# Will this change to a Trainium2 kernel pass its check?

The kernel runs 3 model parts in a row (gemma1b, dsv2, olmo1) on the 8 cores of one Trainium2 chip. It is written with Tile and Bass and kept as a source tree under src/, which a build step joins into one file. The check builds it, runs it in the instruction-level simulator with the race detector on, and compares the outputs with a reference. The source before the change passes.

## The change

~~~diff
--- a/src/common/ffn.py
+++ b/src/common/ffn.py
@@ -1,5 +1,5 @@
 from src.common.consts import ALU
-def lift(nc, s, banks, tiles, depth, gate, up, moving, act_fn, act, hidden, columns, split=0):
+def lift(nc, s, banks, tiles, depth, gate, up, moving, act_fn, act, hidden, columns, split=0, root=None):
     pe, sc, dve = s.pe, s.act, s.dve
     ring, counts, fulls = 3 if split else len(banks), [], {}
     def products(bank, at, w, m, ks):
@@ -22,15 +22,31 @@
                 nc.tensor.wait_ge(dve.sem, counts[i - ring])
             products(bank, 0, gate, m, range(depth))
             fulls[i] = pe.up(products(bank, 256, up, m, range(depth)))
-        nc.scalar.wait_ge(pe.sem, fulls[i])
-        if i >= ring:
-            nc.scalar.wait_ge(dve.sem, counts[i - ring])
-        lit = sc.up(nc.scalar.activation(act(i % ring)[:rows, :columns], bank[:rows, :columns], act_fn))
+        into, got = act(i % ring)[:rows, :columns], bank[:rows, :columns]
+        if root is not None:
+            nc.vector.wait_ge(pe.sem, fulls[i])
+            if i >= ring:
+                nc.vector.wait_ge(dve.sem, counts[i - ring])
+            nc.scalar.wait_ge(dve.sem, dve.up(times_root(nc, into, got, root)))
+        else:
+            nc.scalar.wait_ge(pe.sem, fulls[i])
+            if i >= ring:
+                nc.scalar.wait_ge(dve.sem, counts[i - ring])
+        lit = sc.up(nc.scalar.activation(into, got if root is None else into, act_fn))
         nc.vector.wait_ge(sc.sem, lit)
         counts.append(dve.up(nc.vector.tensor_tensor(hidden(m), act(i % ring)[:rows, :columns], second[:rows, at : at + columns], ALU.mult)))
         if i + ring >= len(tiles) and (not split or len(tiles) <= ring):
             s.free(dve, counts[-1], bank, *[second] * bool(wide))
     return counts
+def times_root(nc, out, gates, root):
+    rows, cores = out.shape[0], root.shape[1]
+    root = root[:rows]
+    if len(out.shape) == 2:
+        split = lambda ap: ap.rearrange("p (c t) -> p c t", c=cores)
+    else:
+        split = lambda ap: ap.rearrange("p i (c t) -> p i c t", c=cores)
+        root = root.unsqueeze(1).to_broadcast([rows, out.shape[1], *root.shape[1:]])
+    return nc.vector.tensor_tensor(split(out), split(gates), root, ALU.mult)
 def lift_waiting(nc, s, tiles, depth, gate, up, moving, place, columns):
     for i in tiles:
         bank, at = place(i)
@@ -38,17 +54,26 @@
             for k in range(depth):
                 last = nc.tensor.matmul(bank[: w(i, k).shape[-1], first : first + columns], w(i, k), moving(k), start=k == 0, stop=k == depth - 1)
     return s.pe.up(last)
-def leave_waiting(nc, s, groups, columns, act_fn, act, hidden):
-    ring, counts = act.shape[1], []
+def leave_waiting(nc, s, groups, columns, act_fn, act, hidden, root):
+    ring, dve, lit, counts = act.shape[1], s.dve, [], []
+    def views(j):
+        bank, tiles, rows = groups[j]
+        got = bank[:rows, : 2 * columns * len(tiles)].rearrange("p (i w c) -> p i w c", i=len(tiles), w=2)
+        return act[:rows, j % ring, : columns * len(tiles)].rearrange("p (i c) -> p i c", i=len(tiles)), got
+    def ready(j):
+        into, got = views(j)
+        if j >= ring:
+            nc.vector.wait_ge(dve.sem, counts[j - ring])
+        nc.scalar.wait_ge(dve.sem, dve.up(times_root(nc, into, got[:, :, 0, :], root)))
+        lit.append(s.act.up(nc.scalar.activation(into, into, act_fn)))
+    ready(0)
     for j, (bank, tiles, rows) in enumerate(groups):
-        n = len(tiles)
-        got = bank[:rows, : 2 * columns * n].rearrange("p (i w c) -> p i w c", i=n, w=2)
-        lit = act[:rows, j % ring, : columns * n].rearrange("p (i c) -> p i c", i=n)
-        if j >= ring:
-            nc.scalar.wait_ge(s.dve.sem, counts[j - ring])
-        nc.vector.wait_ge(s.act.sem, s.act.up(nc.scalar.activation(lit, got[:, :, 0, :], act_fn)))
-        counts.append(s.dve.up(nc.vector.tensor_tensor(hidden(tiles)[:rows], lit, got[:, :, 1, :], ALU.mult)))
-        s.free(s.dve, counts[-1], bank)
+        if j + 1 < len(groups):
+            ready(j + 1)
+        into, got = views(j)
+        nc.vector.wait_ge(s.act.sem, lit[j])
+        counts.append(dve.up(nc.vector.tensor_tensor(hidden(tiles)[:rows], into, got[:, :, 1, :], ALU.mult)))
+        s.free(dve, counts[-1], bank)
 def lower(nc, s, banks, outs, depth, down, hidden, ready, out, columns, view, halves=None, between=None, beside=None, sent=()):
     pe, sc, dve = s.pe, s.act, s.dve
     ring, freed, last_of = len(banks), [], {}
--- a/src/gemma1b/attn_out.py
+++ b/src/gemma1b/attn_out.py
@@ -1,12 +1,14 @@
-from src.common.consts import ALU, GELU, gain
+from src.common.consts import ALU, EPS, GELU, gain
 from src.common import norms
 from src.gemma1b.config import FIRST, HEADS, OWN, SPLIT, TILES, TURN
 def run(env, m):
     nc, lanes, c, b = env.nc, env.lanes, env.c, env.banks
-    uses = [m.ysums0, m.ysums1, c.ident, m.sq, m.xg, m.rs, m.rs2, m.t, m.xt, m.x1, m.x1b, m.h2, m.h2c, c.ones, c.gain, c.eps, *b[4:8]]
+    uses = [m.ysums0, m.ysums1, c.ident, m.sq, m.xg, m.rs, m.root, m.eps2, m.t, m.xt, m.xtg, m.ygg, m.gg, m.x1, m.x1b, m.h2, m.h2c, c.ones, c.gain, c.eps, *b[4:8]]
     with lanes.section("gemma.attn_out", uses) as s:
         s.warm()
         pe, act, dve = s.pe, s.act, s.dve
+        both = dve.up(nc.vector.tensor_tensor(m.gg[:], gain(c, "gemma1b_g_a2"), gain(c, "gemma1b_g_m"), ALU.mult))
+        xtg = dve.up(nc.vector.tensor_tensor(m.xtg[:], m.xt[:], norms.over_tokens(gain(c, "gemma1b_g_m"), OWN), ALU.mult))
         place = b[6][:, : OWN * TILES].rearrange("p (s n t) -> p s n t", s=2, n=TILES)
         for a, z, sums in ((0, SPLIT, m.ysums0), (SPLIT, TILES, m.ysums1)):
             for i in range(2):
@@ -20,28 +22,31 @@
         nc.tensor.wait_ge(act.sem, sq)
         total = pe.up(norms.total(nc, c.ones, b[7][:, :OWN], lambda k: m.sq[:, k, :], TILES))
         nc.vector.wait_ge(act.sem, sq)
-        gains = gain(c, "gemma1b_g_a2").unsqueeze(2).unsqueeze(3).to_broadcast([128, TILES, 2, TURN])
-        yg = dve.up(nc.vector.tensor_tensor(halves(m.xg[:]), y, gains, ALU.mult))
+        nc.vector.wait_ge(dve.sem, xtg)
+        for out, gains in ((m.ygg, m.gg[:]), (m.xg, gain(c, "gemma1b_g_a2"))):
+            yg = dve.up(nc.vector.tensor_tensor(halves(out[:]), y, gains.unsqueeze(2).unsqueeze(3).to_broadcast([128, TILES, 2, TURN]), ALU.mult))
         root = norms.root(nc, s, m.rs[:], b[7][:, :OWN], c.eps[:, 0:1], (pe, total))
         nc.vector.wait_ge(act.sem, root)
         nc.vector.wait_ge(dve.sem, yg)
-        groups, roots, gained = (slice(0, FIRST), slice(FIRST, OWN)), [], []
-        for g, out in zip(groups, (m.x1, m.x1b)):
-            n = g.stop - g.start
-            t = dve.up(nc.vector.tensor_tensor(m.t[:, :, g], m.xg[:, :, g], norms.over_tiles(m.rs[:, g], TILES), ALU.mult))
-            nc.vector.wait_ge(dve.sem, t)
+        groups = slice(0, FIRST), slice(FIRST, OWN)
+        times = lambda ap, g: nc.vector.tensor_tensor(m.t[:, :, g], ap[:, :, g], norms.over_tiles(m.rs[:, g], TILES), ALU.mult)
+        for g, out in zip(groups, (m.h2, m.h2c)):
+            nc.vector.wait_ge(dve.sem, dve.up(times(m.ygg, g)))
+            sent = dve.up(nc.vector.tensor_tensor(out[:], m.xtg[:, :, g], m.t[:, :, g], ALU.add))
+            s.free(dve, sent, out)
+        for g, out, bank in zip(groups, (m.x1, m.x1b), (b[5], b[4])):
+            nc.vector.wait_ge(dve.sem, sent)
+            nc.vector.wait_ge(dve.sem, dve.up(times(m.xg, g)))
             x1 = dve.up(nc.vector.tensor_tensor(out[:], m.xt[:, :, g], m.t[:, :, g], ALU.add))
             nc.scalar.wait_ge(dve.sem, x1)
             sq = act.up(norms.squares(nc, m.sq[:, :, g], out[:]))
-            nc.vector.wait_ge(dve.sem, x1)
-            gained.append(dve.up(nc.vector.tensor_tensor(m.xg[:, :, g], out[:], norms.over_tokens(gain(c, "gemma1b_g_m"), n), ALU.mult)))
             nc.tensor.wait_ge(act.sem, sq)
-            total = pe.up(norms.total(nc, c.ones, b[5][:, g] if g.start == 0 else b[4][:, g], lambda k: m.sq[:, k, g], TILES))
-            roots.append(norms.root(nc, s, m.rs2[:, g], b[5][:, g] if g.start == 0 else b[4][:, g], c.eps[:, 0:1], (pe, total)))
+            total = pe.up(norms.total(nc, c.ones, bank[:, g], lambda k: m.sq[:, k, g], TILES))
+            root = norms.root(nc, s, m.root[:, g], bank[:, g], c.eps[:, 0:1], (pe, total))
+        s.free(act, root, m.root)
         nc.scalar.preload_act_table_set(GELU)
-        for i, out in enumerate((m.h2, m.h2c)):
-            nc.vector.wait_ge(act.sem, roots[i])
-            nc.vector.wait_ge(dve.sem, gained[i])
-            s.free(dve, dve.up(nc.vector.tensor_tensor(out[:], m.xg[:, :, groups[i]], norms.over_tiles(m.rs2[:, groups[i]], TILES), ALU.mult)), out)
-        s.tick(dve)
+        nc.vector.wait_ge(act.sem, root)
+        for g, bank in zip(groups, (b[5], b[4])):
+            dve.up(nc.vector.tensor_scalar(m.eps2[:, g], bank[:, g], EPS[0], EPS[0], ALU.add, ALU.mult))
+        s.tick(act)
 
--- a/src/gemma1b/ffn.py
+++ b/src/gemma1b/ffn.py
@@ -10,10 +10,10 @@
 def _weights(m):
     gate = lambda i, k: m.gate[:, k, AT[i] : AT[i] + ROWS[i]]
     return gate, lambda i, k: m.up0[:, k, AT[i] : AT[i] + ROWS[i]] if k < LATE else m.up1[:, k - LATE, AT[i] : AT[i] + ROWS[i]]
-def _lift(nc, s, m, banks, tiles, hid, moving, columns):
+def _lift(nc, s, m, banks, tiles, hid, moving, columns, root):
     return ffn.lift(
         nc, s, banks, tiles, TILES, *_weights(m), moving,
-        ACT.Gelu_apprx_tanh, lambda i: m.act[:, i, :], lambda i: hid[: ROWS[i], i, :], columns,
+        ACT.Gelu_apprx_tanh, lambda i: m.act[:, i, :], lambda i: hid[: ROWS[i], i, :], columns, root=root,
     )
 def _down(m):
     return lambda n, k: m.down0[: ROWS[k], k, 128 * n : 128 * n + 128] if n < SPLIT else m.down1[: ROWS[k], k, 128 * (n - SPLIT) : 128 * (n - SPLIT) + 128]
@@ -25,11 +25,11 @@
     )
 def first(env, m, more, late):
     nc, b = env.nc, env.banks
-    uses = [m.hall, m.gate, m.up0, m.up1, m.down0, m.down1, m.act, m.hida, m.parta0, m.parta1, *b[:7]]
+    uses = [m.hall, m.roots, m.gate, m.up0, m.up1, m.down0, m.down1, m.act, m.hida, m.parta0, m.parta1, *b[:7]]
     uses += {id(t): t for t in more}.values()
     with env.lanes.section("gemma.ffn", uses) as s:
         s.warm()
-        ready = _lift(nc, s, m, b[0:3], TILES_ROWS, m.hida, lambda k: m.hall[:, :, k, :], 8 * FIRST)
+        ready = _lift(nc, s, m, b[0:3], TILES_ROWS, m.hida, lambda k: m.hall[:, :, k, :], 8 * FIRST, m.roots[:, :, :FIRST])
         out = ffn.in_halves(SPLIT, m.parta0, m.parta1)
         _lower(nc, s, m, b[3:7], range(TILES), m.hida, out, ready, 8 * FIRST, (SPLIT, m.parta0, m.parta1), lambda i: late(s, i))
 def lift_waiting(env, m, *tiles):
@@ -39,8 +39,8 @@
         ffn.lift_waiting(env.nc, s, tiles, TILES, *_weights(m), lambda k: m.hallc[:, :, k, :], place.get, MORE)
 def leave_waiting(env, m):
     groups = [(env.banks[b], tiles, ROWS[tiles[-1]]) for b, tiles in WAIT.items()]
-    with env.lanes.section("gemma.leave", [m.act, m.hidb, *(bank for bank, _, _ in groups)]) as s:
-        ffn.leave_waiting(env.nc, s, groups, MORE, ACT.Gelu_apprx_tanh, m.act, lambda tiles: m.hidb[:, tiles[0] : tiles[-1] + 1, :])
+    with env.lanes.section("gemma.leave", [m.act, m.hidb, m.roots, *(bank for bank, _, _ in groups)]) as s:
+        ffn.leave_waiting(env.nc, s, groups, MORE, ACT.Gelu_apprx_tanh, m.act, lambda tiles: m.hidb[:, tiles[0] : tiles[-1] + 1, :], m.roots[:, :, FIRST:])
 def lower_waiting(env, m):
     banks = [env.banks[i] for i in LOWER_WAIT]
     work = lambda s: ffn.lower_waiting(env.nc, s, range(len(banks) * 4), len(ROWS), _down(m), lambda k: m.hidb[: ROWS[k], k, :], lambda n: (banks[n // 4], MORE * (n % 4)), MORE)
--- a/src/gemma1b/fold.py
+++ b/src/gemma1b/fold.py
@@ -22,10 +22,13 @@
     nc, c, bank = env.nc, env.c, env.banks[6 if second else 5]
     t, sq, yg = _view(m, second)
     x1 = m.x1b if second else m.x1
-    with env.lanes.section("gemma.folded", [m.fold, m.fsq, m.rs2, x1, out, c.ones, c.eps, bank]) as s:
+    eps2 = m.eps2[:, FIRST:] if second else m.eps2[:, :FIRST]
+    with env.lanes.section("gemma.folded", [m.fold, m.fsq, m.rs2, m.eps2, x1, out, c.ident, c.ones, bank]) as s:
         s.warm()
-        total = s.pe.up(norms.total(nc, c.ones, bank[:, :t], lambda k: sq[:, k, :], TILES))
-        root = norms.root(nc, s, m.rs2[:, :t], bank[:, :t], c.eps[:, 0:1], (s.pe, total))
+        nc.tensor.matmul(bank[:, :t], c.ident[:, :], eps2, start=True, stop=False)
+        for k in range(TILES):
+            last = nc.tensor.matmul(bank[:, :t], c.ones[:, :], sq[:, k, :], start=False, stop=k == TILES - 1)
+        root = norms.root(nc, s, m.rs2[:, :t], bank[:, :t], 0.0, (s.pe, s.pe.up(last)))
         nc.vector.wait_ge(s.act.sem, root)
         scaled = s.dve.up(nc.vector.tensor_tensor(yg, yg, norms.over_tiles(m.rs2[:, :t], TILES), ALU.mult))
         nc.vector.wait_ge(s.dve.sem, scaled)
--- a/src/gemma1b/plan.py
+++ b/src/gemma1b/plan.py
@@ -50,6 +50,12 @@
     "x1b": (CONST + 1920, [128, 9, 16], F32),
     "hall": (A + 32800, [128, 8, 9, 32], BF16),
     "hallc": (A + 37408, [128, 8, 9, 16], BF16),
+    "roots": (A + 13280, [128, 8, 48], F32),
+    "eps2": (A + 14816, [128, 48], BF16),
+    "root": (A + 14912, [128, 48], F32),
+    "xtg": (A + 20544, [128, 9, 48], F32),
+    "ygg": (A + 22272, [128, 9, 48], F32),
+    "gg": (A + 24000, [128, 9], F32),
     "act": (A, [128, 3, 256], F32),
     "hida": (A + 3072, [128, 7, 256], BF16),
     "hidb": (A + 52096, [128, 7, 128], BF16),
--- a/src/schedule.py
+++ b/src/schedule.py
@@ -58,7 +58,7 @@
     rows = g_entry.own_rows(env.ins, g, pid), g_entry.query_rows(env.ins, g, pid)
     stream.run(([rows[0]], setup.own_angles(env.ins, t, pid), [wv], [rows[1]], [wq], setup.query_angles(env.ins, env.c, t, pid)))
     setup.identity(nc, env.lanes, env.c, t)
-    with Round(tc, [g.kvall[:], g.ysums0[:], g.ysums1[:], g.hall[:], g.hallc[:]]) as r:
+    with Round(tc, [g.kvall[:], g.ysums0[:], g.ysums1[:], g.hall[:], g.hallc[:], g.roots[:]]) as r:
         g_entry.own(env, g, t)
         setup.fill_gains(nc, env.lanes, env.arena, env.c, t)
         setup.fill_own(nc, env.lanes, env.arena, env.c, t)
@@ -77,13 +77,14 @@
         g_mix.run(env, g)
         r.scatter(1, g.yhead0[:])
         r.scatter(2, g.yhead1[:])
-        stream.sent(env.lanes, arrived=[g.ysums0, g.ysums1])
+        stream.sent(env.lanes)
         stream.gate()
         stream.batch(lifts[2])
         g_attn_out.run(env, g)
         r.gather(3, g.h2[:])
+        stream.sent(env.lanes, [g.pause])
         r.gather(4, g.h2c[:])
-        stream.sent(env.lanes, arrived=[g.hall])
+        r.gather(5, g.root[:], "R p t -> S p R t")
         ffn.warm(env, env.banks[7], g.gate, 5)
         setup.fill_rest(nc, env.lanes, env.arena, env.c, t)
 def gemma_ffn(env, g, d):
~~~

## Review

The change places six new tiles and reuses region A, so the first question is which tiles lie in region A of the gemma plan and at what offsets.

~~~text
$ cat -n src/gemma1b/plan.py | sed -n '1,80p'
1	from src.common.arena import BF16, CONST, F32, WEIGHT as W, WORK as A
2	TABLE = {
3	    "wk0": (W, [128, 4, 256], BF16),
4	    "wk1": (W + 2048, [128, 5, 256], BF16),
5	    "wv": (W + 4608, [128, 9, 256], BF16),
6	    "wq": (W + 9216, [128, 9, 256], BF16),
7	    "wo": (W + 13824, [128, 2, 1152], BF16),
8	    "gate": (W + 22080, [128, 9, 864], BF16),
9	    "up0": (W + 37632, [128, 4, 864], BF16),
10	    "up1": (W + 44544, [128, 5, 864], BF16),
11	    "down0": (W + 53184, [128, 7, 640], BF16),
12	    "down1": (W + 62144, [128, 7, 512], BF16),
13	    "xo": (A, [128, 1152], BF16),
14	    "xt": (A + 2304, [128, 9, 48], F32),
15	    "sq": (A + 4032, [128, 9, 48], BF16),
16	    "xg": (A + 4896, [128, 9, 48], F32),
17	    "rs": (A + 49600, [128, 48], F32),
18	    "kprod": (A + 6624, [128, 4, 48], F32),
19	    "ksq": (A + 7392, [128, 2, 48], BF16),
20	    "krs": (A + 7584, [128, 48], F32),
21	    "kvo": (A + 7776, [128, 4, 48], BF16),
22	    "kvall": (A + 8160, [128, 8, 4, 48], BF16),
23	    "xgo": (A + 11232, [128, 9, 48], BF16),
24	    "xq": (W + 69312, [128, 2, 1152], BF16),
25	    "sqq": (W + 73920, [128, 9, 192], BF16),
26	    "xgq": (A + 20544, [128, 9, 192], BF16),
27	    "vt": (A + 47008, [128, 2, 384], BF16),
28	    "v": (A + 43168, [128, 3, 256], BF16),
29	    "qprod": (A + 15168, [128, 4, 192], F32),
30	    "qsq": (A + 18240, [128, 2, 192], BF16),
31	    "rq": (A + 19008, [128, 2], F32),
32	    "rs2": (A + 19072, [128, 48], F32),
33	    "pause": (W + 79744, [128, 1024], BF16),
34	    "qt": (A + 19776, [128, 2, 192], BF16),
35	    "sm": (A + 20544, [128, 2, 384], F32),
36	    "p": (A + 23616, [128, 2, 384], BF16),
37	    "qraw": (A + 25920, [128, 2, 192], F32),
38	    "kraw": (A + 27456, [128, 2, 48], F32),
39	    "pt": (A + 28224, [128, 3, 192], BF16),
40	    "st": (A + 29376, [128, 16], F32),
41	    "mix": (A + 29440, [128, 2, 192], BF16),
42	    "yhead0": (A + 15168, [128, 8, 5, 24], BF16),
43	    "yhead1": (A + 17088, [128, 8, 4, 24], BF16),
44	    "ysums0": (A + 49792, [128, 8, 5, 24], BF16),
45	    "ysums1": (A + 51712, [128, 8, 4, 24], BF16),
46	    "t": (A + 30208, [128, 9, 48], F32),
47	    "h2": (A + 31936, [128, 9, 32], BF16),
48	    "h2c": (A + 32512, [128, 9, 16], BF16),
49	    "x1": (A + 45280, [128, 9, 32], F32),
50	    "x1b": (CONST + 1920, [128, 9, 16], F32),
51	    "hall": (A + 32800, [128, 8, 9, 32], BF16),
52	    "hallc": (A + 37408, [128, 8, 9, 16], BF16),
53	    "act": (A, [128, 3, 256], F32),
54	    "hida": (A + 3072, [128, 7, 256], BF16),
55	    "hidb": (A + 52096, [128, 7, 128], BF16),
56	    "parta0": (A + 6912, [128, 8, 5, 32], BF16),
57	    "parta1": (A + 9472, [128, 8, 4, 32], BF16),
58	    "partb": (A, [128, 8, 9, 16], BF16),
59	    "sumsa0": (A + 20544, [128, 8, 5, 32], BF16),
60	    "sumsa1": (A + 23104, [128, 8, 4, 32], BF16),
61	    "sumsb": (A + 49792, [128, 8, 9, 16], BF16),
62	    "fold": (A + 11520, [128, 9, 32], F32),
63	    "fsq": (A + 12672, [128, 9, 32], BF16),
64	    "nat": (A + 20736, [128, 1152], BF16),
65	}
~~~

Of the schedule only the hunks of the diff have been printed. The change drops arrived lists, adds a pause and gather 5, the sixth send of the round, so the question is what order the rounds, scatters, gathers and stream calls follow in schedule.py up to line 80.

~~~text
$ cat -n src/schedule.py | sed -n '1,80p'
1	import src.dsv2.attn_out as d_attn_out
2	import src.dsv2.ffn as d_ffn
3	import src.dsv2.fold as d_fold
4	import src.dsv2.keys as d_keys
5	import src.dsv2.latent as d_latent
6	import src.dsv2.layer as d_layer
7	import src.dsv2.mix as d_mix
8	import src.dsv2.output as d_output
9	import src.dsv2.plan as d_plan
10	import src.dsv2.queries as d_queries
11	import src.dsv2.scores as d_scores
12	import src.gemma1b.attn_out as g_attn_out
13	import src.gemma1b.entry as g_entry
14	import src.gemma1b.ffn as g_ffn
15	import src.gemma1b.fold as g_fold
16	import src.gemma1b.keys as g_keys
17	import src.gemma1b.layer as g_layer
18	import src.gemma1b.mix as g_mix
19	import src.gemma1b.output as g_output
20	import src.gemma1b.plan as g_plan
21	import src.gemma1b.queries as g_queries
22	import src.gemma1b.scores as g_scores
23	import src.olmo1.cache as o_cache
24	import src.olmo1.entry as o_entry
25	import src.olmo1.layer as o_layer
26	import src.olmo1.mix as o_mix
27	import src.olmo1.output as o_output
28	import src.olmo1.plan as o_plan
29	import src.olmo1.scores as o_scores
30	import src.olmo1.token as o_token
31	from src.common import ffn, setup
32	from src.common.consts import GELU, LOG_EXP, SILU
33	from src.common.env import Env
34	from src.common.exchange import Round, on_rank0
35	from src.dsv2.config import FOLDED, GEMMA_TILES, OWN, SPLIT
36	def run(tc, ins, outs, stack):
37	    env = Env(tc, ins, stack)
38	    nc = env.nc
39	    g = env.arena.lay("gemma", g_plan.TABLE)
40	    d = env.arena.lay("dsv2", d_plan.TABLE)
41	    o = env.arena.lay("olmo", o_plan.TABLE)
42	    t = setup.place(nc, env.arena)
43	    with tc.manual_schedule():
44	        gemma_attention(env, g, d, t)
45	        gemma_ffn(env, g, d)
46	        dsv2_attention(env, d, g, o)
47	        dsv2_out(env, d, g, o)
48	        dsv2_ffn(env, d, g, o)
49	        tail(env, g, d, o, outs)
50	def gemma_attention(env, g, d, t):
51	    nc, tc, stream = env.nc, env.tc, env.stream
52	    wk0, wk1, wq, wv, wo = g_layer.attention_loads(env, g)
53	    nc.scalar.preload_act_table_set(LOG_EXP)
54	    pid = nc.sync.partition_id()
55	    norm, *gains = setup.first_gains(env.ins, t)
56	    for loads in ([norm], [wk0], [wk1], gains):
57	        stream.batch(*loads, queue=nc.scalar)
58	    rows = g_entry.own_rows(env.ins, g, pid), g_entry.query_rows(env.ins, g, pid)
59	    stream.run(([rows[0]], setup.own_angles(env.ins, t, pid), [wv], [rows[1]], [wq], setup.query_angles(env.ins, env.c, t, pid)))
60	    setup.identity(nc, env.lanes, env.c, t)
61	    with Round(tc, [g.kvall[:], g.ysums0[:], g.ysums1[:], g.hall[:], g.hallc[:]]) as r:
62	        g_entry.own(env, g, t)
63	        setup.fill_gains(nc, env.lanes, env.arena, env.c, t)
64	        setup.fill_own(nc, env.lanes, env.arena, env.c, t)
65	        g_keys.run(env, g, t)
66	        r.gather(0, g.kvo[:])
67	        stream.sent(env.lanes)
68	        stream.gate()
69	        lifts = g_layer.lift_loads(env, g)
70	        stream.run(([wo], [lifts[0]], [lifts[1]]))
71	        setup.fill_queries(nc, env.lanes, env.arena, env.c, t)
72	        setup.mask(nc, env.lanes, env.c, t)
73	        g_queries.run(env, g)
74	        g_entry.residual(env, g)
75	        g_scores.run(env, g)
76	        setup.load_rest(nc, env.ins, env.c, t)
77	        g_mix.run(env, g)
78	        r.scatter(1, g.yhead0[:])
79	        r.scatter(2, g.yhead1[:])
80	        stream.sent(env.lanes, arrived=[g.ysums0, g.ysums1])
~~~

The diff and the plan answer the first question: roots is A+13280 to 14816, eps2 to 14912, root to 15104, and xtg, ygg, gg cover A+20544 to 24036, where xgq, sm, p, sumsa0 and sumsa1 also lie. Lines 61 to 80 show the round's start. What follows line 80 in schedule.py, up to line 159?

~~~text
$ cat -n src/schedule.py | sed -n '80,159p'
80	        stream.sent(env.lanes, arrived=[g.ysums0, g.ysums1])
81	        stream.gate()
82	        stream.batch(lifts[2])
83	        g_attn_out.run(env, g)
84	        r.gather(3, g.h2[:])
85	        r.gather(4, g.h2c[:])
86	        stream.sent(env.lanes, arrived=[g.hall])
87	        ffn.warm(env, env.banks[7], g.gate, 5)
88	        setup.fill_rest(nc, env.lanes, env.arena, env.c, t)
89	def gemma_ffn(env, g, d):
90	    stream = env.stream
91	    stream.gate()
92	    down0, down1 = g_layer.lower_loads(env, g)
93	    more = d_layer.attention_loads(env, d)
94	    stream.run((down0, down1, [more["w_q"]], [more["w_kv"]], [more["w_lift"]], more["w_o"]))
95	    d_ffn.prepare(env, d.gate0, d.gate1, d.up0)
96	    d_keys.prepare(env, d)
97	    tensors, queries = d_layer.fold(env, d)
98	    def late(s, i):
99	        if i == 3:
100	            env.nc.scalar.preload_act_table_set(LOG_EXP)
101	        elif i > 4:
102	            queries(s, [i - 5])
103	    g_ffn.first(env, g, tensors, late)
104	def dsv2_attention(env, d, g, o):
105	    nc, tc, stream = env.nc, env.tc, env.stream
106	    lifts = d_layer.lift_loads(env, d)
107	    with Round(tc, [g.sumsa0[:], g.sumsa1[:], d.yall[:], d.latall[:]]) as r:
108	        r.scatter(0, g.parta0[:])
109	        r.scatter(1, g.parta1[:])
110	        stream.sent(env.lanes)
111	        stream.gate()
112	        stream.batch(lifts[0])
113	        g_ffn.lift_waiting(env, g, 0, 1, 2)
114	        g_fold.start(env, g, 0)
115	        g_fold.start(env, g, 1)
116	        g_fold.finish(env, g, False, d.y0a)
117	        g_ffn.lift_waiting(env, g, 3)
118	        r.gather(2, d.y0a[:])
119	        tensors, queries = d_layer.fold(env, d)
120	        d_latent.run(env, d, (tensors, lambda s: queries(s, range(FOLDED, GEMMA_TILES))))
121	        r.gather(3, d.lat[:])
122	        stream.sent(env.lanes)
123	        stream.gate()
124	        stream.run([load] for load in lifts[1:3])
125	        g_ffn.lift_waiting(env, g, 4, 5, 6)
126	        nc.scalar.preload_act_table_set(GELU)
127	        g_ffn.leave_waiting(env, g)
128	        d_ffn.prepare(env, d.up1)
129	        d_ffn.prepare_lower(env, d)
130	        stream.batch(lifts[3])
131	        nc.scalar.preload_act_table_set(LOG_EXP)
132	        d_queries.squares(env, d)
133	        d_queries.products(env, d)
134	        d_queries.turn(env, d)
135	        d_keys.rotary(env, d)
136	        d_keys.run(env, d)
137	    env.nc.gpsimd.tensor_copy(env.c.y0t[:, :, :OWN], d.y0a[:])
138	    d_scores.run(env, d, g_ffn.lower_waiting(env, g))
139	def dsv2_out(env, d, g, o):
140	    stream = env.stream
141	    with Round(env.tc, [d.sumsx[:], d.sums0[:], d.sums1[:], d.hall2a[:], d.hall2b[:], g.sumsb[:]]) as r:
142	        d_mix.start(env, d)
143	        r.scatter(0, d.partx[:])
144	        d_mix.products(env, d, 0)
145	        r.scatter(1, d.part0[:])
146	        d_mix.products(env, d, 1)
147	        r.scatter(2, d.part1[:])
148	        d_attn_out.run(env, d, False)
149	        r.gather(3, d.h2a[:])
150	        g_ffn.leave_lower(env, g)
151	        r.scatter(5, g.partb[:])
152	        d_attn_out.run(env, d, True)
153	        r.gather(4, d.h2b[:])
154	        stream.sent(env.lanes, [g.pause])
155	        env.nc.scalar.preload_act_table_set(SILU)
156	        d_ffn.lift(env, d)
157	def dsv2_ffn(env, d, g, o):
158	    stream = env.stream
159	    stream.gate()
~~~

With the diff, lines 84 to 141 show roots used by g_ffn.first at 103 and leave_waiting at 127, and the first part of eps2 used by g_fold.finish at 116. Line 34 of schedule.py places Round in src/common/exchange.py. How does Round size its semaphores, and can it take a sixth send?

~~~text
$ cat -n src/common/exchange.py | sed -n '1,60p'
1	from concourse import mybir
2	from concourse.libnrt import get_dma_mask_from_physical, logical_to_physical_core_id, PhysicalAddress
3	CHIP = [list(range(8))]
4	class Round:
5	    OPEN = 3
6	    def __init__(self, tc, into):
7	        self.tc, self.into, self.open = tc, into, []
8	    def __enter__(self):
9	        self.ctx = self.tc.collective(replica_groups=CHIP, shared_outs=self.into, sems=2 * len(self.into))
10	        self.cc = self.ctx.__enter__()
11	        return self
12	    def __exit__(self, *exc):
13	        if exc[0] is None:
14	            self._end(0)
15	        return self.ctx.__exit__(*exc)
16	    def _end(self, but):
17	        while len(self.open) > but:
18	            sem, mine = self.open.pop(0)
19	            self.cc.wait_inc(sem, self.tc.nc.gpsimd.remote_dma_broadcast_local_sem_inc, acquire_for_writing=[mine], block_collective=True)
20	    def _send(self, i, mine, **how):
21	        self._end(self.OPEN)
22	        ended = self.cc.sems[len(self.into) + i]
23	        count = self.cc.remote_dma_broadcast_einops(self.into[i], mine, remote_sem=self.cc.sems[i], local_sem=ended, **how)
24	        self.open.append((ended, mine))
25	        self.cc.wait_inc(self.cc.sems[i], count, acquire=[self.into[i]])
26	    def gather(self, i, mine, pattern="R p n t -> S p R n t"):
27	        self._send(i, mine, repeat=pattern)
28	    def scatter(self, i, mine, pattern="R p S n t -> S p R n t"):
29	        self._send(i, mine, rearrange=pattern)
30	    def last_send(self):
31	        return self.cc.last_trigger
32	    def to_rank0(self, i, mine, place):
33	        tc, cc, every = self.tc, self.cc, self.into[i]
34	        for arm in tc.SwitchCoreId(engines=[mybir.EngineType.Pool], n=128):
35	            rank = arm.logical % 8
36	            if rank:
37	                pid, rid, mask = _route(arm, 0)
38	                cc.remote_dma(place(rank), mine, remote_sem=cc.sems[i], pid=pid, routing_id=rid, dma_engine_mask=mask)
39	            else:
40	                phys = [logical_to_physical_core_id(arm.logical + r, arm.node_id_4) for r in range(8)]
41	                total = sum(get_dma_mask_from_physical(p, phys[0]).bit_count() for p in phys[1:])
42	                cc.wait_inc(cc.sems[i], total, acquire=[every])
43	def _route(arm, rank):
44	    phys = logical_to_physical_core_id(arm.logical - arm.logical % 8 + rank, arm.node_id_4)
45	    to = PhysicalAddress.from_phys(phys, node_id=arm.node_id_4)
46	    return to.pnc, to.rid, get_dma_mask_from_physical(int(arm) % 128, phys)
47	def on_rank0(tc, body):
48	    for arm in tc.SwitchCoreId(engines=[mybir.EngineType.SP], n=128):
49	        if arm.logical % 8 == 0:
50	            body()
~~~

Round takes 2 * len(into) semaphores, and before each new send _end leaves at most three open. attn_out writes (sum + EPS[0]) * EPS[0] to eps2 and fold.py adds it by ident, while the waits on sent, yg and root order t, ygg and rs. Open hazards: dsv2 tiles over roots, eps2, root, xtg or pause; where does dsv2 place its tiles?

~~~text
$ cat -n src/dsv2/plan.py | sed -n '1,80p'
1	from src.common.arena import BF16, CONST, F32, WEIGHT as W, WORK as A
2	TABLE = {
3	    "wkv": (W + 69312, [128, 16, 576], BF16),
4	    "wq": (W + 87744, [128, 16, 384], BF16),
5	    "wqr": (W + 100032, [128, 9, 128], BF16),
6	    "lift": (W + 104128, [128, 4, 512], BF16),
7	    "wo": (W + 108224, [128, 2, 2048], BF16),
8	    "gate0": (W + 116480, [128, 5568], BF16),
9	    "gate1": (W + 127616, [128, 5568], BF16),
10	    "up0": (W, [128, 5568], BF16),
11	    "up1": (W + 11136, [128, 5568], BF16),
12	    "down0": (W + 22272, [128, 6, 1024], BF16),
13	    "down1": (W + 34560, [128, 6, 1024], BF16),
14	    "wtmp": (A + 39712, [128, 2, 384], F32),
15	    "y0a": (CONST + 5536, [128, 9, 32], BF16),
16	    "yall": (W + 138752, [128, 8, 9, 32], BF16),
17	    "sqall": (W + 143360, [128, 9, 256], BF16),
18	    "rsq": (A + 53952, [128, 2], F32),
19	    "yg": (A + 25152, [128, 16, 32], BF16),
20	    "xga": (A + 13280, [128, 16, 6], F32),
21	    "xgb": (A + 13664, [128, 16, 26], F32),
22	    "sq": (A + 15328, [128, 9, 32], BF16),
23	    "sqa": (A + 15328, [128, 16, 6], BF16),
24	    "sqb": (A + 15520, [128, 16, 26], BF16),
25	    "lv": (A + 13280, [128, 4, 256], BF16),
26	    "rs": (A + 17376, [128, 32], F32),
27	    "lat": (A + 17504, [128, 5, 32], BF16),
28	    "latg": (A + 17824, [128, 4, 32], F32),
29	    "lsq": (A + 18336, [128, 4, 32], BF16),
30	    "lrs": (A + 18592, [128, 32], F32),
31	    "mixa": (A + 18720, [128, 2, 48], BF16),
32	    "mixb": (A + 18912, [128, 2, 208], BF16),
33	    "latall": (A + 29920, [128, 8, 5, 32], BF16),
34	    "q": (A + 32480, [128, 3, 256], BF16),
35	    "kn": (A + 34016, [128, 2, 256], BF16),
36	    "kr": (A + 16352, [128, 2, 256], BF16),
37	    "v": (A + 36064, [128, 2, 256], BF16),
38	    "t": (A + 47008, [128, 2, 256], F32),
39	    "kt": (A + 20736, [128, 2, 256], F32),
40	    "sm": (W + 146944, [128, 4, 256], F32),
41	    "st": (A + 53888, [128, 16], F32),
42	    "p": (W + 138752, [128, 4, 256], BF16),
43	    "pt": (W + 144896, [128, 2, 2, 256], BF16),
44	    "partx": (A + 37088, [128, 8, 16, 6], BF16),
45	    "part0": (A + 38624, [128, 8, 8, 26], BF16),
46	    "part1": (A + 41952, [128, 8, 8, 26], BF16),
47	    "sumsx": (A + 22848, [128, 8, 16, 6], BF16),
48	    "sums0": (A + 24384, [128, 8, 8, 26], BF16),
49	    "sums1": (A + 27712, [128, 8, 8, 26], BF16),
50	    "x1": (A + 32480, [128, 16, 32], F32),
51	    "h2a": (A + 16352, [128, 16, 6], BF16),
52	    "h2b": (A + 16544, [128, 16, 26], BF16),
53	    "hall2a": (A + 3328, [128, 8, 16, 6], BF16),
54	    "hall2b": (A + 4864, [128, 8, 16, 26], BF16),
55	    "ha": (A + 17504, [128, 16, 48], BF16),
56	    "hb0": (A + 37088, [128, 8, 208], BF16),
57	    "hb1": (A + 40416, [128, 8, 208], BF16),
58	    "act": (A + 34560, [128, 3, 208], F32),
59	    "hida": (A + 19744, [128, 6, 48], BF16),
60	    "hidb": (A, [128, 6, 208], BF16),
61	    "parta": (A + 23232, [128, 8, 16, 6], BF16),
62	    "sumsa": (A + 24768, [128, 8, 16, 6], BF16),
63	    "partb0": (A + 37920, [128, 8, 8, 26], BF16),
64	    "partb1": (A + 41248, [128, 8, 8, 26], BF16),
65	    "sumsb0": (A + 44576, [128, 8, 8, 26], BF16),
66	    "sumsb1": (A + 47904, [128, 8, 8, 26], BF16),
67	    "y1t": (A + 51232, [128, 16, 32], BF16),
68	    "nat0": (A + 23232, [128, 1024], BF16),
69	    "nat1": (A + 20736, [128, 1024], BF16),
70	}
~~~

How does arena.py lay tables over one another, and does it check or release overlapping tiles?

~~~text
$ cat -n src/common/arena.py | sed -n '1,50p'
1	from types import SimpleNamespace
2	from concourse import mybir
3	BF16, F32 = mybir.dt.bfloat16, mybir.dt.float32
4	CONST, WORK, WEIGHT, END = 0, 7616, 61696, 212800
5	class Arena:
6	    def __init__(self, nc, stack):
7	        self.nc = nc
8	        self.base = -(-nc.sbuf_base // 64) * 64
9	        self.slab = stack.enter_context(nc.sbuf_tensor("arena", [128, END // 4], F32, align_bytes=64))
10	        assert nc.sbuf_base - self.base >= END, (nc.sbuf_base, self.base)
11	        self.banks = [stack.enter_context(nc.psum_tensor(f"bank{i}", [128, 512], F32)) for i in range(8)]
12	    def lay(self, prefix, table):
13	        out = {}
14	        for name, (at, shape, dtype) in table.items():
15	            size = 2 if dtype == BF16 else 4
16	            for n in shape[1:]:
17	                size *= n
18	            assert at % 32 == 0 and at + size <= END, (prefix, name, at, size)
19	            out[name] = self.nc.alloc_sbuf_tensor_at(f"{prefix}_{name}", shape, dtype, offset=self.base + at)
20	        return SimpleNamespace(**out)
21	def half(bank):
22	    return bank[:, :].bitcast(BF16)
~~~

The schedule's line 127 was seen to call leave_waiting, and the second fold lies later. At which place after line 157 does the second gemma fold, which reads eps2, come?

~~~text
$ cat -n src/schedule.py | sed -n '157,230p'
157	def dsv2_ffn(env, d, g, o):
158	    stream = env.stream
159	    stream.gate()
160	    stream.run(d_layer.lower_loads(env, d))
161	    more = o_layer.loads(env, o)
162	    stream.run((more["k"][:2], more["k"][2:]))
163	    env.nc.scalar.preload_act_table_set(LOG_EXP)
164	    g_fold.start(env, g)
165	    d_ffn.pack_more(env, d)
166	    g_fold.finish(env, g, True, env.c.y0t)
167	    env.nc.scalar.preload_act_table_set(SILU)
168	    d_ffn.lift_piece(env, d, 0, 3, split=SPLIT)
169	    d_ffn.lower(env, d)
170	    g_output.rows(env, g)
171	def settle(env, *last):
172	    env.nc.sync.clobber_nop([env.nc.sync.lower_ap(t[:]) for t in last])
173	def tail(env, g, d, o, outs):
174	    nc, tc = env.nc, env.tc
175	    y0, y1 = g_output.buffer(env), d_output.buffers(env)
176	    into = [d.sumsa[:], o.hall[:], o.mixall[:], d.sumsb0[:], d.sumsb1[:], o.res[:], y0[:], y1[0][:], y1[1][:], o.rows[:]]
177	    with Round(tc, into) as r:
178	        r.scatter(0, d.parta[:])
179	        env.stream.sent(env.lanes)
180	        env.stream.gate()
181	        more = o_layer.loads(env, o)
182	        env.stream.run((more["qkv"][:1], more["qkv"][1:]))
183	        g_output.own(env, g, y0)
184	        r.to_rank0(6, g.nat[:48, :], g_output.place(y0))
185	        d_ffn.lift_piece(env, d, 3, 6)
186	        nc.scalar.preload_act_table_set(LOG_EXP)
187	        d_fold.first(env, d)
188	        o_entry.start(env, o, d.y1t)
189	        o_entry.finish(env, o)
190	        r.gather(1, o.h[:])
191	        env.stream.sent(env.lanes)
192	        env.stream.gate()
193	        env.stream.run((more["v"][:2], more["v"][2:], more["wo"]))
194	        r.scatter(5, d.y1t[:, :, 0:6].rearrange("p (s n) t -> p s n t", s=8))
195	        o_scores.prepare(env, o)
196	        for chunk in range(4):
197	            o_cache.run(env, o, chunk)
198	        d_ffn.lower_piece(env, d, 0, 4)
199	        o_token.run(env, o)
200	        d_ffn.lower_piece(env, d, 4, 9)
201	        r.scatter(3, d.partb0[:])
202	        d_ffn.lower_piece(env, d, 9, 14, o_scores.products(env, o, each=4))
203	        o_scores.weights(env, o)
204	        d_ffn.lower_piece(env, d, 14, 16)
205	        r.scatter(4, d.partb1[:])
206	        o_scores.flip(env, o)
207	        o_mix.run(env, o)
208	        r.gather(2, o.mix[:])
209	        on_rank0(tc, lambda: g_output.store(env, y0, outs[0], after=r.last_send()))
210	        d_fold.second(env, d, 0)
211	        d_output.rows(env, d, 0, outs[1], g_output.place)
212	        r.to_rank0(7, d.nat0[:32, :], g_output.place(y1[0]))
213	        on_rank0(tc, lambda: d_output.store(env, y1, 0, outs[1]))
214	        d_fold.second(env, d, 1)
215	        d_output.rows(env, d, 1, outs[1], g_output.place)
216	        r.to_rank0(8, d.nat1[:32, :], g_output.place(y1[1]))
217	        o_output.project(env, o)
218	        r.to_rank0(9, o.y[:48, :], o_output.place(o.rows))
219	        o_output.store_own(env, o, outs[2])
220	        settle(env, d.sumsa, d.down0, d.down1, o.hall, o.mix, d.nat0, d.sumsb0, d.sumsb1, o.pt, o.p, o.new, o.st, o.s, o.hp, o.t, o.inv, o.vt, o.qr, o.prod,
221	               d.hidb, d.partb0, d.partb1, o.k0, o.k1, o.k2, o.k3, o.v0, o.v1, o.v2, o.v3, o.wq, o.wk, o.wv, *env.banks[:6])
222	        on_rank0(tc, lambda: (d_output.store(env, y1, 1, outs[1]), o_output.store(env, o, outs[2])))
223	        settle(env, d.nat1, d.y1t, o.y, o.yt, o.mixall, o.res, o.wo0, o.wo1, *env.banks[6:])
~~~

The dsv2 plan shows lv at A+13280 with 2048 bytes and xgb at A+13664 with 1664 bytes, both ending at A+15328; lv covers roots and eps2, xgb covers eps2 and roots from A+13664 on, while schedule.py line 166 reads eps2 late. Which lines of dsv2 write lv, xga or xgb?

~~~text
$ grep -rnE '\blv\b|\bxg[ab]\b' src
src/dsv2/plan.py:20:    "xga": (A + 13280, [128, 16, 6], F32),
src/dsv2/plan.py:21:    "xgb": (A + 13664, [128, 16, 26], F32),
src/dsv2/plan.py:25:    "lv": (A + 13280, [128, 4, 256], BF16),
src/dsv2/attn_out.py:10:    xg, sq, out = (m.xgb, m.sqb, m.h2b) if second else (m.xga, m.sqa, m.h2a)
src/dsv2/keys.py:5:    with env.lanes.section("dsv2.rotary", [m.latall, m.lv, m.kr, m.kt, c.turn32, c.cos2, c.sin2, b[1]]) as s:
src/dsv2/keys.py:11:        s.free(pool, pool.up(nc.gpsimd.tensor_copy(m.lv[:].rearrange("p k (c j) -> p c k j", c=8), m.latall[:, :, :L, :])), m.lv)
src/dsv2/keys.py:23:    with env.lanes.section("dsv2.keys", [m.latall, m.lv, m.lift, m.kn, m.v, *b]) as s:
src/dsv2/keys.py:34:                last = nc.tensor.matmul(b[2 + i][:, :256], m.lv[:, k, 128 * i : 128 * i + 128], w, start=k == 0, stop=k == L - 1)
~~~

The src grep shows keys.py line 11 writing all of lv, and attn_out.py of dsv2 picks xgb at line 10. Does its body write xgb over the bytes of eps2 before schedule.py line 166 reads them?

~~~text
$ cat -n src/dsv2/attn_out.py | sed -n '1,50p'
1	from src.common import ffn, norms
2	from src.common.consts import ALU, gain
3	from src.dsv2.config import FIRST, GEMMA_TILES as G, OWN, SPLIT, TILES
4	from src.dsv2.ffn import pack as ffn_pack
5	def run(env, m, second):
6	    nc, lanes, c, b = env.nc, env.lanes, env.c, env.banks
7	    a, z = (FIRST, OWN) if second else (0, FIRST)
8	    t = z - a
9	    parts, n = ((m.sums0, m.sums1), SPLIT) if second else ((m.sumsx,), TILES)
10	    xg, sq, out = (m.xgb, m.sqb, m.h2b) if second else (m.xga, m.sqa, m.h2a)
11	    banks, total = ((b[7], b[5]), b[6]) if second else ((b[0],), b[1])
12	    uses = [*parts, m.x1, sq, xg, m.rs, out, m.y0a, c.ident, c.ones, c.gain, c.eps, total, *banks] + [m.hall2a, m.ha] * second
13	    with lanes.section("dsv2.attn_out", uses) as s:
14	        pe, act, dve = s.pe, s.act, s.dve
15	        s.warm()
16	        fulls = [ffn.fold(nc, pe, c.ident, bank[:, : n * t], lambda r: sums[:, r, :, :]) for bank, sums in zip(banks, parts)]
17	        squared = []
18	        for i, (full, bank) in enumerate(zip(fulls, banks)):
19	            y = bank[:, : n * t].rearrange("p (n t) -> p n t", n=n)
20	            nc.vector.wait_ge(pe.sem, full)
21	            for first, last, res in ((0, G, 0), (G, TILES, G)):
22	                first, last = max(first, n * i), min(last, n * i + n)
23	                if first < last:
24	                    residual = m.y0a[:, first - res : last - res, a:z]
25	                    x1 = dve.up(nc.vector.tensor_tensor(m.x1[:, first:last, a:z], residual, y[:, first - n * i : last - n * i, :], ALU.add))
26	            tiles = slice(n * i, n * i + n)
27	            nc.scalar.wait_ge(dve.sem, x1)
28	            squared.append(act.up(norms.squares(nc, sq[:, tiles, :], m.x1[:, tiles, a:z])))
29	            nc.vector.wait_ge(dve.sem, x1)
30	            gains = norms.over_tokens(gain(c, "dsv2_g_m")[:, tiles], t)
31	            scaled = dve.up(nc.vector.tensor_tensor(xg[:, tiles, :], m.x1[:, tiles, a:z], gains, ALU.mult))
32	        for k in range(TILES):
33	            if k % n == 0:
34	                nc.tensor.wait_ge(act.sem, squared[k // n])
35	            last = nc.tensor.matmul(total[:, :t], c.ones[:, :], sq[:, k, :], start=k == 0, stop=k == TILES - 1)
36	        root = norms.root(nc, s, m.rs[:, a:z], total[:, :t], c.eps[:, 2:3], (pe, pe.up(last)))
37	        if second:
38	            s.free(dve, ffn_pack(nc, s, m), m.ha)
39	        nc.vector.wait_ge(act.sem, root)
40	        nc.vector.wait_ge(dve.sem, scaled)
41	        s.free(dve, dve.up(nc.vector.tensor_tensor(out[:], xg[:], norms.over_tiles(m.rs[:, a:z], TILES), ALU.mult)), out)
42	        s.tick(dve)
~~~

dsv2 attn_out.py line 31 writes xgb for all tiles. arena.py lays every tile with alloc_sbuf_tensor_at at fixed offsets, so two names may hold the same bytes. Where do the libraries track bytes of fixed tensors that share an address?

~~~text
$ grep -rnE 'def alloc_sbuf_tensor_at|def .*(alias|shares_bytes|overlap)|no longer (holds|owns)|another tensor('"'"'s)?\b|different tensor|(reads?|reading) .*(after|since) .*(overwr|reus|wrote)' lib/concourse
(library or docs, not printed)
~~~

Grep pointed to lib/concourse/bass_interp_rust.pyi line 462 for a check that raises on another tensor's bytes. Does this check run by default, and how does it treat bytes last written by a different tensor?

~~~text
$ cat -n lib/concourse/bass_interp_rust.pyi | sed -n '450,480p'
(library or docs, not printed)
~~~

The overlap of eps2 rests on seen plan lines; another open hazard is ordering in ffn.py. Which waits of lift and leave_waiting bound the ring in the old source?

~~~text
$ cat -n src/common/ffn.py | sed -n '1,60p'
1	from src.common.consts import ALU
2	def lift(nc, s, banks, tiles, depth, gate, up, moving, act_fn, act, hidden, columns, split=0):
3	    pe, sc, dve = s.pe, s.act, s.dve
4	    ring, counts, fulls = 3 if split else len(banks), [], {}
5	    def products(bank, at, w, m, ks):
6	        for k in ks:
7	            last = nc.tensor.matmul(bank[: w(m, k).shape[-1], at : at + columns], w(m, k), moving(k), start=k == 0, stop=k == depth - 1)
8	        return last
9	    if split:
10	        for ks in (range(split), range(split, depth)):
11	            for i, (m, _) in enumerate(tiles[:ring]):
12	                products(banks[2 * i], 0, gate, m, ks)
13	                last = products(banks[2 * i + 1], 0, up, m, ks)
14	                if ks[-1] == depth - 1:
15	                    fulls[i] = pe.up(last)
16	    for i, (m, rows) in enumerate(tiles):
17	        wide = split and i < ring
18	        bank, second = (banks[2 * i], banks[2 * i + 1]) if wide else (banks[i % ring],) * 2
19	        at = 0 if wide else 256
20	        if not wide:
21	            if i >= ring:
22	                nc.tensor.wait_ge(dve.sem, counts[i - ring])
23	            products(bank, 0, gate, m, range(depth))
24	            fulls[i] = pe.up(products(bank, 256, up, m, range(depth)))
25	        nc.scalar.wait_ge(pe.sem, fulls[i])
26	        if i >= ring:
27	            nc.scalar.wait_ge(dve.sem, counts[i - ring])
28	        lit = sc.up(nc.scalar.activation(act(i % ring)[:rows, :columns], bank[:rows, :columns], act_fn))
29	        nc.vector.wait_ge(sc.sem, lit)
30	        counts.append(dve.up(nc.vector.tensor_tensor(hidden(m), act(i % ring)[:rows, :columns], second[:rows, at : at + columns], ALU.mult)))
31	        if i + ring >= len(tiles) and (not split or len(tiles) <= ring):
32	            s.free(dve, counts[-1], bank, *[second] * bool(wide))
33	    return counts
34	def lift_waiting(nc, s, tiles, depth, gate, up, moving, place, columns):
35	    for i in tiles:
36	        bank, at = place(i)
37	        for w, first in ((gate, at), (up, at + columns)):
38	            for k in range(depth):
39	                last = nc.tensor.matmul(bank[: w(i, k).shape[-1], first : first + columns], w(i, k), moving(k), start=k == 0, stop=k == depth - 1)
40	    return s.pe.up(last)
41	def leave_waiting(nc, s, groups, columns, act_fn, act, hidden):
42	    ring, counts = act.shape[1], []
43	    for j, (bank, tiles, rows) in enumerate(groups):
44	        n = len(tiles)
45	        got = bank[:rows, : 2 * columns * n].rearrange("p (i w c) -> p i w c", i=n, w=2)
46	        lit = act[:rows, j % ring, : columns * n].rearrange("p (i c) -> p i c", i=n)
47	        if j >= ring:
48	            nc.scalar.wait_ge(s.dve.sem, counts[j - ring])
49	        nc.vector.wait_ge(s.act.sem, s.act.up(nc.scalar.activation(lit, got[:, :, 0, :], act_fn)))
50	        counts.append(s.dve.up(nc.vector.tensor_tensor(hidden(tiles)[:rows], lit, got[:, :, 1, :], ALU.mult)))
51	        s.free(s.dve, counts[-1], bank)
52	def lower(nc, s, banks, outs, depth, down, hidden, ready, out, columns, view, halves=None, between=None, beside=None, sent=()):
53	    pe, sc, dve = s.pe, s.act, s.dve
54	    ring, freed, last_of = len(banks), [], {}
55	    def product(i, n, k):
56	        last = nc.tensor.matmul(banks[i % ring][:, :columns], down(n, k), hidden(k), start=k == 0, stop=k == depth - 1)
57	        full = pe.up(last) if k == depth - 1 else None
58	        if beside:
59	            next(beside, None)
60	        return full
~~~

By the stub bass_interp_rust.pyi, lines 461 to 465, check_uninitialized_reads is True by default (it can be switched off where a run does not test its data), and a read of unwritten bytes, or of bytes that another tensor wrote last, then raises. keys.py line 11 writes all of lv. The old ffn.py waits bound the ring, and the new ones keep them. Does the read of eps2 after lv and xgb fail?

## Verdict

1. The change sends unscaled h2 and the root, reads gate products from PSUM and writes them, scaled by the root, to act, and keeps eps2 = (sum + EPS[0]) * EPS[0] for the folds. The old fold took its bias from c.eps.
2. attn_out order closes: the waits on sent, yg and root cover t, ygg and rs. The ring waits in ffn.py survive (lines 26 and 47 before).
3. Sends: Round sizes its semaphores from into (exchange.py line 9), and _end keeps few sends open, so a sixth send fits. pause (W+79744) meets wkv, loaded later (schedule.py line 94); a block is unlikely, though Tile's ordering was not read.
4. roots (A+13280 to 14816) is read at schedule.py line 127, before lv is written at line 135. root ends at A+15104, below qprod at A+15168.
5. The hazard that weighs most is eps2, A+14816 to 14912. Its second part, from A+14880, is read by finish(second) at schedule.py line 166. Before that, keys.py line 11 writes all of lv (A+13280 to 15328, from line 135), and dsv2 attn_out.py line 31 writes all of xgb (A+13664 to 15328, from line 152). Both cover it, and nothing rewrites eps2.
6. Waits cannot repair this program order. The simulator's default check raises on bytes last written through another tensor (bass_interp_rust.pyi lines 461 to 463), so the ident matmul in fold.py should fail as a bad read.

Forecast: bad read.

## The check

~~~text
tile_stack_gemma1b_dsv2_olmo1.py: 48 modules, 2081 lines
E   concourse.bass_interp.WorkerFailure: Worker process crashed during simulation: 1 (exit code 1), 2 (exit code 1), 3 (exit code 1), 4 (exit code 1), 5 (exit code 1), 8 (exit code 1)
E   Worker 1 raised RuntimeError: Attempt to read data for sbuf tensor timed_kernel/gemma_eps2_162 (id: 75) accessed memory that's potentially conflicting with
E     - timed_kernel/dsv2_xgb_197 (debug: Some(OpDebugInfo(OpDebugInfoData { op_name: None, tensorizer_id: None, filename: Some("tile_stack_gemma1b_dsv2_olmo1.py"), lineno: Some(22), bass_funcname: Some("common_arena__Arena.lay"), kernel_name: Some("test_tile_stack_gemma1b_dsv2_olmo1:timed_kernel"), 
E    [len(self.mem_ids) = 211]
E   caused by RuntimeError: in instruction I-2397: OpDebugInfo(OpDebugInfoData { op_name: None, tensorizer_id: None, filename: Some("tile_stack_gemma1b_dsv2_olmo1.py"), lineno: Some(87), bass_funcname: Some("common_order__Engine.__getattr__.<locals>.call"), kernel_name: Some("test_tile_stack_gemma1b_dsv2_olmo1:timed_kernel"), 
E   (The other workers' errors are in this exception's `raised`, and on stderr.)
1 failed
~~~

## Finding the cause

The run answers the question: reading gemma_eps2 raised because dsv2_xgb had conflicting bytes, at I-2397. A new place must stay free from gemma attn_out to the second fold. Which tables place tiles from CONST, and is CONST+7520 to 7616 free in them?

~~~text
$ grep -rnE '\(CONST|CONST \+|CONST,' src
src/gemma1b/plan.py:1:from src.common.arena import BF16, CONST, F32, WEIGHT as W, WORK as A
src/gemma1b/plan.py:50:    "x1b": (CONST + 1920, [128, 9, 16], F32),
src/common/arena.py:4:CONST, WORK, WEIGHT, END = 0, 7616, 61696, 212800
src/common/consts.py:3:from src.common.arena import BF16, CONST, F32
src/common/consts.py:15:    "ident": (CONST, [128, 128], BF16),
src/common/consts.py:16:    "ones": (CONST + 256, [128, 128], BF16),
src/common/consts.py:17:    "ident32": (CONST + 512, [128, 128], F32),
src/common/consts.py:18:    "turn32": (CONST + 1024, [128, 128], BF16),
src/common/consts.py:19:    "turn64": (CONST + 1280, [128, 128], BF16),
src/common/consts.py:20:    "gain": (CONST + 1536, [128, ROWS], F32),
src/common/consts.py:21:    "mask1": (CONST + 1920, [128, 2, 384], BF16),
src/common/consts.py:22:    "mask2": (CONST + 3456, [128, 2, 256], BF16),
src/common/consts.py:23:    "cos2": (CONST + 4480, [128, 256], BF16),
src/common/consts.py:24:    "sin2": (CONST + 4992, [128, 256], BF16),
src/common/consts.py:25:    "pos": (CONST + 5504, [128, 6], F32),
src/common/consts.py:26:    "eps": (CONST + 7424, [128, 6], F32),
src/common/consts.py:27:    "ones32": (CONST + 7456, [128, 1], F32),
src/common/consts.py:28:    "weights2": (CONST + 7488, [128, 2], BF16),
src/common/consts.py:29:    "cs1": (CONST + 5536, [128, 2, 48], BF16),
src/common/consts.py:30:    "csq": (CONST + 5728, [128, 2, 192], BF16),
src/common/consts.py:31:    "y0t": (CONST + 6528, [128, 9, 48], BF16),
src/dsv2/plan.py:1:from src.common.arena import BF16, CONST, F32, WEIGHT as W, WORK as A
src/dsv2/plan.py:15:    "y0a": (CONST + 5536, [128, 9, 32], BF16),
~~~

The grep above covers names built from CONST. What does the whole constant table hold after weights2 at CONST+7488, and where does it end?

~~~text
$ cat -n src/common/consts.py | sed -n '1,60p'
1	import math
2	from concourse import mybir
3	from src.common.arena import BF16, CONST, F32
4	ALU, ACT = mybir.AluOpType, mybir.ActivationFunctionType
5	FAR = -1e30
6	D1, D2 = math.sqrt(1152.0), math.sqrt(2048.0)
7	GAINS = {
8	    "gemma1b_g_a": (0, 9, 1.0, 1.0), "gemma1b_g_a2": (9, 9, 1.0, D1), "gemma1b_g_m": (18, 9, 1.0, D1), "gemma1b_g_m2": (27, 9, 1.0, D1),
9	    "gemma1b_g_kn": (36, 2, 0.0, 16.0), "gemma1b_g_qn": (38, 2, 0.0, 1.0),
10	    "dsv2_g_a": (40, 16, 0.0, 1.0), "dsv2_g_m": (56, 16, 0.0, D2), "dsv2_g_c": (72, 4, 0.0, math.sqrt(512.0)), "olmo1_g_a": (76, 16, 0.0, D2),
11	}
12	LATER = 40
13	ROWS = 94
14	TABLE = {
15	    "ident": (CONST, [128, 128], BF16),
16	    "ones": (CONST + 256, [128, 128], BF16),
17	    "ident32": (CONST + 512, [128, 128], F32),
18	    "turn32": (CONST + 1024, [128, 128], BF16),
19	    "turn64": (CONST + 1280, [128, 128], BF16),
20	    "gain": (CONST + 1536, [128, ROWS], F32),
21	    "mask1": (CONST + 1920, [128, 2, 384], BF16),
22	    "mask2": (CONST + 3456, [128, 2, 256], BF16),
23	    "cos2": (CONST + 4480, [128, 256], BF16),
24	    "sin2": (CONST + 4992, [128, 256], BF16),
25	    "pos": (CONST + 5504, [128, 6], F32),
26	    "eps": (CONST + 7424, [128, 6], F32),
27	    "ones32": (CONST + 7456, [128, 1], F32),
28	    "weights2": (CONST + 7488, [128, 2], BF16),
29	    "cs1": (CONST + 5536, [128, 2, 48], BF16),
30	    "csq": (CONST + 5728, [128, 2, 192], BF16),
31	    "y0t": (CONST + 6528, [128, 9, 48], BF16),
32	}
33	EPS = [1152 * 1e-6, 256 * 1e-12, 2048 * 1e-6, 512 * 1e-12, 1e-6]
34	LOG_EXP, GELU, SILU = "natural_log_exp_and_others", "gelu_apprx_tanh_and_others", "silu_and_others"
35	def gain(c, name):
36	    first, rows, _, _ = GAINS[name]
37	    return c.gain[:, first : first + rows]
~~~

Tiles can also be placed by other bases than CONST. Which calls of lay or alloc_sbuf_tensor_at in src give further tables, and do any reach below the work area at 7616?

~~~text
$ grep -rnE '\.lay\(|alloc_sbuf|WORK|\(A - |\beps2\b' src
src/olmo1/plan.py:1:from src.common.arena import BF16, F32, WEIGHT as W, WORK as A
src/gemma1b/plan.py:1:from src.common.arena import BF16, CONST, F32, WEIGHT as W, WORK as A
src/gemma1b/plan.py:54:    "eps2": (A + 14816, [128, 48], BF16),
src/gemma1b/fold.py:25:    eps2 = m.eps2[:, FIRST:] if second else m.eps2[:, :FIRST]
src/gemma1b/fold.py:26:    with env.lanes.section("gemma.folded", [m.fold, m.fsq, m.rs2, m.eps2, x1, out, c.ident, c.ones, bank]) as s:
src/gemma1b/fold.py:28:        nc.tensor.matmul(bank[:, :t], c.ident[:, :], eps2, start=True, stop=False)
src/gemma1b/attn_out.py:6:    uses = [m.ysums0, m.ysums1, c.ident, m.sq, m.xg, m.rs, m.root, m.eps2, m.t, m.xt, m.xtg, m.ygg, m.gg, m.x1, m.x1b, m.h2, m.h2c, c.ones, c.gain, c.eps, *b[4:8]]
src/gemma1b/attn_out.py:50:            dve.up(nc.vector.tensor_scalar(m.eps2[:, g], bank[:, g], EPS[0], EPS[0], ALU.add, ALU.mult))
src/schedule.py:39:    g = env.arena.lay("gemma", g_plan.TABLE)
src/schedule.py:40:    d = env.arena.lay("dsv2", d_plan.TABLE)
src/schedule.py:41:    o = env.arena.lay("olmo", o_plan.TABLE)
src/common/arena.py:4:CONST, WORK, WEIGHT, END = 0, 7616, 61696, 212800
src/common/arena.py:19:            out[name] = self.nc.alloc_sbuf_tensor_at(f"{prefix}_{name}", shape, dtype, offset=self.base + at)
src/common/setup.py:24:    t = arena.lay("setup", TEMPS)
src/common/env.py:11:        self.c = self.arena.lay("const", consts.TABLE)
src/dsv2/plan.py:1:from src.common.arena import BF16, CONST, F32, WEIGHT as W, WORK as A
~~~

The greps show no tile between CONST+7492 and the work area: weights2 at CONST+7488 takes 4 bytes, and the work area starts at 7616. Thus 7520 to 7616 holds 48 BF16 values exactly. Does the kernel pass with eps2 there, or does another fault follow?

The message names a read of gemma_eps2 that meets bytes written through dsv2_xgb. The change placed eps2 at A+14816 to 14912 in gemma1b/plan.py line 54, but its second part is read late, by finish(second) in schedule.py. Between its write in gemma attn_out and that read, dsv2 keys.py line 11 writes lv (A+13280 to 15328) and dsv2 attn_out.py line 31 writes xgb (A+13664 to 15328), so the bytes from A+14880 belong to xgb when fold.py line 28 reads them. Before the change fold.py took the bias from c.eps at CONST+7424, whose bytes no table shares. eps2 needs 96 bytes that stay free as long; CONST+7520 to 7616 has them, after weights2 and before the work area.

~~~diff
--- a/src/gemma1b/plan.py
+++ b/src/gemma1b/plan.py
@@ -51,7 +51,7 @@
     "hall": (A + 32800, [128, 8, 9, 32], BF16),
     "hallc": (A + 37408, [128, 8, 9, 16], BF16),
     "roots": (A + 13280, [128, 8, 48], F32),
-    "eps2": (A + 14816, [128, 48], BF16),
+    "eps2": (CONST + 7520, [128, 48], BF16),
     "root": (A + 14912, [128, 48], F32),
     "xtg": (A + 20544, [128, 9, 48], F32),
     "ygg": (A + 22272, [128, 9, 48], F32),
~~~

The read of eps2 in the second fold likely finds its own bytes, and the check likely passes. The fault left open is a small one: the scheme's rounding, or the ordering of pause, which this patch leaves as it was.

~~~text
tile_stack_gemma1b_dsv2_olmo1.py: 48 modules, 2081 lines
Relative error of output 0 in the simulator: 5.162e-03
Relative error of output 1 in the simulator: 6.762e-03
Relative error of output 2 in the simulator: 7.605e-03
1 passed
~~~

## Why

The change placed eps2 in src/gemma1b/plan.py at A+14816 to 14912. gemma attn_out writes it early, but its second part, from A+14880, is read by g_fold.finish in src/schedule.py. In between, dsv2 keys.py line 11 writes lv and dsv2 attn_out.py line 31 writes xgb, both over those bytes. The failing run named a read of gemma_eps2 potentially conflicting with dsv2_xgb; it does not show lv's share separately. With the one edit that moved eps2 to CONST+7520, the check passed.

In these runs, the bias kept for the second fold failed where dsv2 tiles were written over its bytes between its write and that read, and held where none were, as with c.eps before the change and eps2 at CONST+7520 in the version that passed.

Read before the verdict: src/gemma1b/plan.py:1-80, src/schedule.py:1-80, src/schedule.py:80-159, src/common/exchange.py:1-60, src/dsv2/plan.py:1-80, src/common/arena.py:1-50, src/schedule.py:157-230, src/dsv2/attn_out.py:1-50, lib/concourse/bass_interp_rust.pyi:450-480, src/common/ffn.py:1-60.
